# Will this change to a Trainium2 kernel pass its check?

The kernel runs 3 model parts in a row (f5, fnetb, gmlpl) on the 8 cores of one Trainium2 chip. It is written with Tile and Bass and kept as a source tree under src/, which a build step joins into one file. The check builds it, runs it in the instruction-level simulator with the race detector on, and compares the outputs with a reference. The source before the change passes.

## The change

~~~diff
--- a/src/fnetb/ffn.py
+++ b/src/fnetb/ffn.py
@@ -1,51 +1,74 @@
-from src.common import bias
-from src.common.ctx import ACT
+from src.common.ctx import ACT, ALU
 from src.common.pe import accumulate, seed, transpose
+from src.fnetb import norm, rank
 from src.fnetb.config import HALF, KD, KH, OWN, W_DOWN, W_UP
 CUTS = ((0, 8), (8, KH))
-def enter(k):
+def enter(k, n, z):
+    nc, z16, half = k.nc, k["fb.z16"], HALF // 2
+    nc.scalar.copy(out=z16[:, :half], in_=z[:, :half])
+    nc.vector.tensor_copy(out=z16[:, half:], in_=z[:, half:])
     tr = k.arena.bank("fb.x1T")[:, 0, :].rearrange("p (k t) -> p k t", t=128)
     for c in range(3):
-        transpose(k, tr[:, c, :], k["fb.xa"][:, 128 * c : 128 * c + 128])
-    out = k["fb.x1T"][:].rearrange("p (h c) t -> p h c t", h=2)
-    k.nc.vector.tensor_copy(out=out, in_=tr[:, :3, :].rearrange("p c (h t) -> p h c t", h=2))
+        transpose(k, tr[:, c, :], z16[:, 128 * c : 128 * c + 128])
+    nc.vector.bn_stats(out=k["fb.stat"][:, 0:6], in_=z)
+    for t in range(KD):
+        src, out, gain = tr[:, t % 3, OWN * (t // 3) : OWN * (t // 3) + OWN], k["fb.x1T"][:, t, :], rank.gain(k, n, t)
+        if t % 3 == 0:
+            nc.scalar.activation(out=out, in_=src, func=ACT.Copy, scale=gain)
+        else:
+            nc.vector.tensor_scalar_mul(out, src, gain)
     k.exchange.to_partner([(k["fb.y1T"][:], k["fb.x1T"][:])])
-def up(k, n, x, bank, cut):
+def at(bank, m):
+    first = OWN * (m % CUTS[0][1])
+    return bank[:, 0, first : first + OWN]
+def up(k, n, x, bank, tiles):
+    for m in tiles:
+        pairs = [(W_UP[n].view(k, t, 128 * m, 128), x[:, t, :]) for t in range(KD)]
+        accumulate(k, at(bank, m), pairs, start=m % CUTS[0][1] == 0, stop=False)
+def close(k, n, rows, scale, hid, bank, cut):
     for m in range(*cut):
-        out = bank[:, 0, OWN * (m - cut[0]) : OWN * (m - cut[0]) + OWN]
-        pairs = [(W_UP[n].view(k, t, 128 * m, 128), x[:, t, :]) for t in range(KD)]
-        last = accumulate(k, out, [bias.column(k, f"fb.up{n}", OWN, 128 * m)] + pairs)
-    return last
-def bend(k, hid, bank, cut):
-    src = bank[:, 0, : OWN * (cut[1] - cut[0])].rearrange("p (m t) -> p m t", t=OWN)
-    return k.tables.activate(hid[:, slice(*cut), :], src, ACT.Gelu_apprx_tanh)
+        k.nc.tensor.matmul(at(bank, m), lhsT=k[f"fb.rank{n}"][:, 128 * m : 128 * m + 128], rhs=rows, start=False, stop=m == cut[1] - 1)
+    count = cut[1] - cut[0]
+    shape = [128, count, OWN]
+    pre, src = (x.rearrange("p (m t) -> p m t", t=OWN) for x in (k["fb.pre"][:, : OWN * count], bank[:, 0, : OWN * count]))
+    k.nc.vector.tensor_tensor(out=pre, in0=src, in1=scale.unsqueeze(1).broadcast_to(shape), op=ALU.mult)
+    k.tables.activate(hid[:, slice(*cut), :], pre, ACT.Gelu_apprx_tanh)
 def down(k, n, hid, bank, tiles, ours=False):
     for t in tiles:
         for h in range(2):
-            done = k.nc.tensor.matmul(
-                bank[64 * h : 64 * h + 64, 0, :HALF], lhsT=hid[:, t, :], rhs=W_DOWN[n].view(k, t, HALF * h, HALF), start=t == 0 and not ours, stop=t == KH - 1 and not ours
+            k.nc.tensor.matmul(
+                bank[64 * h : 64 * h + 64, 0, :HALF], lhsT=hid[:, t, :], rhs=W_DOWN[n].view(k, t, HALF * h, HALF),
+                start=t == 0 and not ours, stop=t == KH - 1 and not ours,
             )
-    return done
-def theirs(k, n):
-    pipe, banks, total = k.pipe, [k.arena.bank("fb.hid", 2 + i) for i in range(2)], k.arena.bank("fb.theirs")
-    tiles = [k["fb.y1T"], k["fb.hidU"], k["c.idb"], k["c.bias"], *W_UP[n].tiles_of(k), *W_DOWN[n].tiles_of(k), *banks, total]
-    with pipe.section(tiles):
-        ready = []
-        for bank, cut in zip(banks, CUTS):
-            pipe.wait("act", pipe.mark("pe", up(k, n, k["fb.y1T"], bank, cut)))
-            ready.append(pipe.mark("act", bend(k, k["fb.hidU"], bank, cut)))
-        k.tables.swap(ACT.Sqrt)
-        for mark, cut in zip(ready, CUTS):
-            pipe.wait("pe", mark)
-            last = down(k, n, k["fb.hidU"], total, range(*cut))
-        pipe.mark("pe", last)
-    return total
-def run(k, n, residual):
-    for i, cut in enumerate(CUTS):
-        bank = k.arena.bank("fb.hid", i)
-        up(k, n, k["fb.x1T"], bank, cut)
-        bend(k, k["fb.hidT"], bank, cut)
-    total, give, nc = theirs(k, n), k["fb.give"], k.nc
+def run(k, n, z, send, fill):
+    nc, st, small = k.nc, k["fb.stat"], k.arena.bank("fb.small")[:, 0, :]
+    banks, mine, yours = [k.arena.bank("fb.hid", i) for i in range(4)], k["fb.x1T"], k["fb.y1T"]
+    enter(k, n, z)
+    up(k, n, mine, banks[0], range(0, 2))
+    ps = norm.meet(k)
+    up(k, n, mine, banks[0], range(2, 8))
+    sd, rs = norm.deviation(k, ps), st[:, 13:14]
+    k.tables.swap(ACT.Gelu_apprx_tanh)
+    rank.collect(k, ps[:, 0:1], sd, rs)
+    up(k, n, mine, banks[1], range(8, KH))
+    up(k, n, yours, banks[2], range(0, 3))
+    rank.turn(k, small)
+    send()
+    up(k, n, yours, banks[2], range(3, 5))
+    scale = rank.scales(k, small, k["fb.rows"][:], 0)
+    for bank, cut in zip(banks[:2], CUTS):
+        close(k, n, k["fb.rows"][:], scale, k["fb.hidT"], bank, cut)
+    norm.apply(k, z, ps, f"a{n}", rs, (k["fb.res"][:], k["fb.bb"][:, n, :]))
+    up(k, n, yours, banks[2], range(5, 8))
+    up(k, n, yours, banks[3], range(8, KH))
+    scale = rank.scales(k, small, k["fb.rowsP"][:], 1)
+    for bank, cut in zip(banks[2:], CUTS):
+        close(k, n, k["fb.rowsP"][:], scale, k["fb.hidU"], bank, cut)
+    residual = norm.split(k, "fb.res", k["fb.res"])
+    k.tables.swap(ACT.Sqrt)
+    fill()
+    total, give = k.arena.bank("fb.theirs"), k["fb.give"]
+    down(k, n, k["fb.hidU"], total, range(KH))
     for copy, cut in ((nc.scalar.copy, slice(0, 160)), (nc.vector.tensor_copy, slice(160, HALF))):
         copy(out=give[:, cut], in_=total[:, 0, cut])
     k.exchange.to_partner([(k["fb.take"][:], give[:])])
--- a/src/fnetb/norm.py
+++ b/src/fnetb/norm.py
@@ -1,24 +1,33 @@
 from src.common.ctx import ACT, ALU
-from src.common.norm import moments
 from src.common.pe import warm
-def run(k, name, z, out16, out32=None, shift=None):
-    nc, st = k.nc, k["fb.stat"]
-    moments(k, st[:, 6:8], st[:, 0:6].unsqueeze(1), [z])
-    ps = k.arena.bank("fb.moments")[:, 0, :]
+def meet(k):
+    nc, st, ps = k.nc, k["fb.stat"], k.arena.bank("fb.moments")[:, 0, :]
+    nc.vector.bn_aggr(out=st[:, 6:8], in_=st[:, 0:6].unsqueeze(1))
     nc.tensor.matmul(ps[:, 0:2], lhsT=k["c.avg"][:], rhs=st[:, 6:8], start=True, stop=True)
     nc.tensor.matmul(ps[:, 2:3], lhsT=k["c.dif"][:], rhs=st[:, 6:7], start=True, stop=True)
-    warm(k, 1.1, "fb.warm2")
+    return ps
+def deviation(k, ps):
+    nc, st = k.nc, k["fb.stat"]
     nc.scalar.activation(out=st[:, 11:12], in_=ps[:, 2:3], func=ACT.Square)
     nc.vector.tensor_scalar(out=st[:, 10:11], in0=ps[:, 1:2], scalar1=k["c.eps"][:, 0:1], scalar2=None, op0=ALU.add)
     k.tables.activate(st[:, 12:13], st[:, 11:12], ACT.Sqrt, bias=st[:, 10:11])
-    if name[0] == "a":
-        k.tables.swap(ACT.Gelu_apprx_tanh)
-    xg = k["fb.xg"]
-    nc.vector.scalar_tensor_tensor(out=xg[:], in0=z, scalar=ps[:, 0:1], in1=k[f"fb.g_{name}"][:], op0=ALU.subtract, op1=ALU.mult)
-    nc.vector.reciprocal(out=st[:, 12:13], in_=st[:, 12:13])
-    for out, add in ((out16, k[f"fb.b_{name}"][:]), (out32, shift)):
-        if out is not None:
-            nc.vector.scalar_tensor_tensor(out=out, in0=xg[:], scalar=st[:, 12:13], in1=add, op0=ALU.mult, op1=ALU.add)
+    return st[:, 12:13]
+def apply(k, z, ps, name, rs, *outs):
+    vector, xg = k.nc.vector, k["fb.xg"]
+    vector.scalar_tensor_tensor(out=xg[:], in0=z, scalar=ps[:, 0:1], in1=k[f"fb.g_{name}"][:], op0=ALU.subtract, op1=ALU.mult)
+    rs = rs() if callable(rs) else rs
+    for out, shift in outs:
+        vector.scalar_tensor_tensor(out=out, in0=xg[:], scalar=rs, in1=shift, op0=ALU.mult, op1=ALU.add)
+def second(k, n, z, *outs):
+    nc, st, name = k.nc, k["fb.stat"], f"b{n}"
+    nc.vector.bn_stats(out=st[:, 0:6], in_=z)
+    ps = meet(k)
+    warm(k, 1.1, "fb.warm2")
+    sd = deviation(k, ps)
+    def rs():
+        nc.vector.reciprocal(out=sd, in_=sd)
+        return sd
+    apply(k, z, ps, name, rs, *((out, k[f"fb.b_{name}"][:] if shift is None else shift) for out, shift in outs))
 def split(k, name, x, high=None):
     if high is None:
         high = k[f"{name}h"]
--- a/src/fnetb/plan.py
+++ b/src/fnetb/plan.py
@@ -1,5 +1,5 @@
 from src.common.arena import BF16, F32, Banks, Slot
-from src.fnetb.config import HALF, KD, KH, NORMS, OWN, W_COS, W_DOWN, W_SIN, W_UP
+from src.fnetb.config import HALF, HH, KD, KH, NORMS, OWN, W_COS, W_DOWN, W_SIN, W_UP
 SLOTS = [
     *W_COS.slots("f5.attend", "fb.mix1"),
     *W_SIN.slots("f5.attend", "fb.mix1"),
@@ -20,7 +20,20 @@
     Slot("fb.ab", (128, KD, 128), BF16, "fb.mix0", "fb.mix1"),
     Slot("fb.stat", (128, 16), F32, "fb.mix0", "fb.down1"),
     Slot("fb.xg", (128, HALF), F32, "fb.mix0", "fb.down1"),
-    Slot("fb.xa", (128, HALF), BF16, "fb.mix0", "fb.down1"),
+    Slot("fb.z16", (128, HALF), BF16, "fb.mix0", "fb.mix1"),
+    Slot("fb.arows", (4 * KD, 128), BF16, "f5.proj", "f5.hand"),
+    Slot("fb.acols", (128, 4 * KD), F32, "f5.hand", "fb.mix1"),
+    Slot("fb.mixed", (128, 2, KD, 8), BF16, "f5.hand", "fb.mix1"),
+    Slot("fb.pick", (128, 2, 8), BF16, "f5.hand", "fb.mix1"),
+    Slot("fb.mask", (8, 1), F32, "f5.front", "fb.mix1"),
+    Slot("fb.sel", (8, 128), BF16, "f5.front", "fb.up1"),
+    Slot("fb.high", (8, 512), BF16, "f5.hand", "fb.mix1"),
+    *[Slot(f"fb.rank{n}", (8, HH), BF16, first, f"fb.up{n}") for n, first in ((0, "f5.hand"), (1, "fb.mix1"))],
+    Slot("fb.s", (128, 8), BF16, "fb.mix0", "fb.up1"),
+    Slot("fb.rows", (8, OWN), BF16, "fb.mix0", "fb.up1"),
+    Slot("fb.rowsP", (8, OWN), BF16, "f5.hand", "fb.up1"),
+    Slot("fb.scales", (128, 2, OWN), F32, "fb.mix0", "fb.up1"),
+    Slot("fb.pre", (128, 512), F32, "fb.up0", "fb.up1"),
     Slot("fb.res", (128, HALF), F32, "fb.mix0", "fb.down1"),
     Slot("fb.bb", (128, 2, HALF), F32, "f5.proj", "fb.down1"),
     Slot("fb.x1T", (128, KD, OWN), BF16, "fb.mix0", "fb.up1"),
@@ -42,6 +55,9 @@
     "fb.warm2": Banks((7,)),
     "fb.x1T": Banks((6,), 1, BF16),
     "fb.hid": Banks((0, 1, 2, 7)),
+    "fb.acols": Banks((6,)),
+    "fb.rank": Banks((5, 6)),
+    "fb.small": Banks((6,)),
     "fb.ours": Banks((3,)),
     "fb.theirs": Banks((4,)),
 }
--- /dev/null
+++ b/src/fnetb/rank.py
@@ -0,0 +1,60 @@
+from src.common import bias
+from src.common.consts import band
+from src.common.ctx import ALU
+from src.common.pe import accumulate
+from src.common.rows import columns, load_rows
+from src.fnetb.config import HH, KD, OWN, W_UP
+N = 8
+def constants(k):
+    pool, mask, sel = k.nc.gpsimd, k["fb.mask"], k["fb.sel"]
+    pool.memset(mask[:], 0.0)
+    band(k.nc, mask[:], 4, -1.0)
+    pool.memset(sel[:], 1.0)
+    for base, rise in ((-5, 1), (6, -1)):
+        pool.affine_select(out=sel[:], in_=sel[:], compare_op=ALU.is_ge, fill=0.0, base=base, pattern=[[0, 128]], channel_multiplier=rise)
+def load(k):
+    for n in range(2):
+        for i, name in enumerate("gb"):
+            load_rows(k, k["fb.arows"], [(KD * (2 * n + i), k.ins[f"fnetb_{name}_a{n}"][:])], k.nc.sync)
+def gain(k, n, t):
+    at = 2 * KD * n + t
+    return k["fb.acols"][:, at : at + 1]
+def vectors(k):
+    vector, cols, mixed, pick = k.nc.vector, k["fb.acols"], k["fb.mixed"], k["fb.pick"]
+    columns(k, cols, k["fb.arows"], 4 * KD, "fb.acols")
+    vector.memset(mixed[:], 0.0)
+    vector.memset(pick[:], 0.0)
+    for n in range(2):
+        for i, (first, count) in enumerate(((0, 2), (2, 3))):
+            at = KD * (2 * n + i)
+            vector.tensor_copy(out=mixed[:, n, :, first : first + count], in_=cols[:, at : at + KD].unsqueeze(2).broadcast_to([128, KD, count]))
+        row = bias.ROWS[f"fb.up{n}"][0]
+        vector.tensor_copy(out=pick[:, n, 2:5], in_=k["c.idb"][:, row : row + 1].broadcast_to([128, 3]))
+def sums(k, n):
+    at, rank = bias.ROWS[f"fb.up{n}"][1], k[f"fb.rank{n}"]
+    for q in range(HH // 512):
+        ps, cut = k.arena.bank("fb.rank", q)[:N, 0, :], slice(512 * q, 512 * q + 512)
+        pairs = [(k["fb.mixed"][:, n, t, :], W_UP[n].view(k, t, 512 * q, 512)) for t in range(KD)]
+        accumulate(k, ps, [(k["fb.pick"][:, n, :], k["c.bias"][:, at + 512 * q : at + 512 * q + 512])] + pairs)
+        k.nc.scalar.copy(out=k["fb.high"][:], in_=ps)
+        k.nc.vector.scalar_tensor_tensor(out=rank[:, cut], in0=k["fb.high"][:], scalar=k["fb.mask"][:, 0:1], in1=ps, op0=ALU.mult, op1=ALU.add)
+def collect(k, mean, sd, rs):
+    vector, s = k.nc.vector, k["fb.s"]
+    vector.tensor_scalar_mul(s[:, 0:1], mean, -1.0)
+    vector.scalar_tensor_tensor(out=s[:, 1:2], in0=mean, scalar=-1.0, in1=s[:, 0:1], op0=ALU.mult, op1=ALU.subtract)
+    vector.tensor_copy(out=s[:, 2:5:2], in_=sd.broadcast_to([128, 2]))
+    vector.tensor_tensor(out=s[:, 3:4], in0=sd, in1=s[:, 2:3], op=ALU.subtract)
+    vector.reciprocal(out=rs, in_=sd)
+    vector.tensor_copy(out=s[:, 5:6], in_=rs)
+    vector.tensor_tensor(out=s[:, 6:7], in0=rs, in1=s[:, 5:6], op=ALU.subtract)
+    vector.memset(s[:, 7:8], 0.0)
+def turn(k, ps):
+    k.nc.tensor.matmul(ps[:N, 0:OWN], lhsT=k["fb.s"][0:OWN, :], rhs=k["c.idb"][0:OWN, 0:OWN], start=True, stop=True)
+    k.nc.vector.tensor_copy(out=k["fb.rows"][:], in_=ps[:N, 0:OWN])
+    k.exchange.to_partner([(k["fb.rowsP"][:], k["fb.rows"][:])])
+def scales(k, ps, rows, i):
+    at = ps[:, OWN * (1 + i) : OWN * (2 + i)]
+    k.nc.tensor.matmul(at, lhsT=k["fb.sel"][:], rhs=rows, start=True, stop=True)
+    k.nc.scalar.copy(out=k["fb.scales"][:, i, :], in_=at)
+    return k["fb.scales"][:, i, :]
+
--- a/src/gmlpl/inner.py
+++ b/src/gmlpl/inner.py
@@ -13,7 +13,7 @@
                 out=out[:, t, :], in0=w.view(k, t, 0, CH), scalar=column(k, "g_a0", t), in1=extra[:], op0=ALU.mult, op1=ALU.add
             )
         else:
-            vector.tensor_scalar_mul(out[:, t, :], w.view(k, t, 0, CH), column(k, "g_a0", t))
+            k.nc.scalar.activation(out=out[:, t, :], in_=w.view(k, t, 0, CH), func=ACT.Copy, scale=column(k, "g_a0", t))
 def prepare_v(k):
     nc, shift = k.nc, k["g.shift"]
     total, rest = (k.arena.bank("g.rows", i)[:, 0, :CH] for i in range(2))
--- a/src/schedule.py
+++ b/src/schedule.py
@@ -10,6 +10,7 @@
 from src.fnetb import load as fb_load
 from src.fnetb import mix as fb_mix
 from src.fnetb import norm as fb_norm
+from src.fnetb import rank
 from src.fnetb import plan as fb_plan
 from src.gmlpl import inner, outer, position
 from src.gmlpl import load as g_load
@@ -18,7 +19,7 @@
 ORDER += [f"fb.{stage}{n}" for n in range(2) for stage in ("mix", "up", "down")] + ["g.in", "g.out", "end"]
 SLOTS = consts.SLOTS + bias.SLOTS + stream.SLOTS + plan.SLOTS + fb_plan.SLOTS + g_plan.SLOTS
 BANKS = plan.BANKS | fb_plan.BANKS | g_plan.BANKS
-TAIL = ("fb.y1T", "f5.low", "fb.take", "g.x", "g.bns", "fb.out", "g.parts", "g.out")
+TAIL = ("fb.y1T", "fb.rowsP", "f5.low", "fb.take", "g.x", "g.bns", "fb.out", "g.parts", "g.out")
 ENGINES = {getattr(mybir.EngineType, name) for name in ("PE", "Activation", "DVE", "Pool", "SP")}
 def run(k):
     with k.tc.sbuf_pool(name="arena", bufs=1) as sbuf, k.tc.psum_pool(name="banks", bufs=1) as psum:
@@ -36,6 +37,7 @@
     front.run(k)
     load.second(k)
     proj.split(k)
+    rank.constants(k)
     qkv.run(k, BankRing(k.arena, "f5.ring"))
     load.biases(k)
     load.small(k)
@@ -49,6 +51,7 @@
     fb_load.up(k, 0, (2,))
     fb_load.down(k, 0)
     fb_load.vectors(k)
+    rank.load(k)
     g_load.small(k)
     k.exchange.ready(*(k[name][:] for name in ("f5.g2T", "f5.take", "fb.x0")), sends=5)
     proj.keep(k, 0, proj.gate(k, 0))
@@ -60,11 +63,12 @@
     fb_load.up(k, 1, (0, 1))
     fb_hand.enter(k)
     k.stream.pause(arrived=k["fb.x0"][0:1, 0, 0:1])
-    k.exchange.ready(*(k[name][:] for name in ("fb.y1T", "f5.side", "fb.take", "fb.x1")), sends=5)
+    k.exchange.ready(*(k[name][:] for name in ("fb.y1T", "fb.rowsP", "f5.side", "fb.take", "fb.x1")), sends=6)
+    rank.vectors(k)
     fb_mix.prepare(k)
+    rank.sums(k, 0)
     fb_load.spread(k, 0)
     position.vectors(k)
-    warm(k, 1.2, "fb.warm")
 def fnetb(k):
     own = [k["fb.first"]]
     for n in range(2):
@@ -77,29 +81,24 @@
         else:
             fb_load.down(k, 1, (4, 5))
             g_load.half(k, "u")
-        fb_norm.run(k, f"a{n}", z, k["fb.xa"][:], k["fb.res"][:], k["fb.bb"][:, n, :])
-        fb_ffn.enter(k)
-        residual = fb_norm.split(k, "fb.res", k["fb.res"])
-        hand.send_low(k) if n else hand.send_side(k)
         k.stream.pause(arrived=k["fb.y1T"][0:1, 0, 0:1])
         hand.store_next(k) if n else fb_load.down(k, 1, (2, 3))
-        inner.fold(k, "u" if n else "v")
-        z = fb_ffn.run(k, n, residual)
+        z = fb_ffn.run(k, n, z, lambda: (hand.send_low if n else hand.send_side)(k), lambda: inner.fold(k, "u" if n else "v"))
         if n == 0:
-            fb_norm.run(k, "b0", z, k["fb.x2"][:], k["fb.own"][:], k["fb.b_b0"][:])
+            fb_norm.second(k, 0, z, (k["fb.x2"][:], None), (k["fb.own"][:], None))
             fb_hand.again(k)
             own = fb_norm.split(k, "fb.own", k["fb.own"], k["fb.x2"])
             k.stream.pause(arrived=k["fb.x1"][0:1, 0, 0:1])
-            k.exchange.ready(*(k[name][:] for name in TAIL), sends=10)
-            inner.prepare_v(k)
+            k.exchange.ready(*(k[name][:] for name in TAIL), sends=11)
+            rank.sums(k, 1)
             fb_load.spread(k, 1)
-            warm(k, 1.5, "fb.warm")
         else:
-            fb_norm.run(k, "b1", z, k["fb.x2"][:])
+            fb_norm.second(k, 1, z, (k["fb.x2"][:], None))
             fb_hand.leave(k)
             k.stream.pause(arrived=k["g.x"][0:1, 0, 0:1])
             g_load.out(k)
             hand.store(k)
+            inner.prepare_v(k)
             inner.prepare_u(k)
             position.prepare(k)
             position.added(k)
~~~

## Review

The change starts the up matmuls of each fnetb layer before its first norm is applied, and adds rank.py. Its new slots and banks in fnetb/plan.py are placed by src/common/arena.py. This read asks how Slot and Banks place bytes, and what happens when lifetimes overlap.

~~~text
$ cat -n src/common/arena.py | sed -n '1,75p'
1	import random
2	from dataclasses import dataclass
3	from concourse import mybir
4	F32, BF16 = mybir.dt.float32, mybir.dt.bfloat16
5	SBUF_BYTES = 206 * 1024
6	BANK_BYTES = 2048
7	WIDTH = {F32: 4, BF16: 2}
8	@dataclass(frozen=True)
9	class Slot:
10	    name: str
11	    shape: tuple
12	    dtype: object
13	    first: str
14	    last: str
15	    @property
16	    def nbytes(self):
17	        size = WIDTH[self.dtype]
18	        for n in self.shape[1:]:
19	            size *= n
20	        return -(-size // 32) * 32
21	def pack(slots, index):
22	    at, done = {}, []
23	    for s in slots:
24	        lo, hi = index[s.first], index[s.last]
25	        spot = 0
26	        for a, b in sorted((a, b) for a, b, i, j in done if i <= hi and lo <= j):
27	            if spot + s.nbytes <= a:
28	                break
29	            spot = max(spot, b)
30	        if spot + s.nbytes > SBUF_BYTES:
31	            return None
32	        at[s.name] = spot
33	        done.append((spot, spot + s.nbytes, lo, hi))
34	    return at
35	def place(slots, order):
36	    index = {stage: i for i, stage in enumerate(order)}
37	    for i, stage in enumerate(order):
38	        live = sum(s.nbytes for s in slots if index[s.first] <= i <= index[s.last])
39	        assert live <= SBUF_BYTES, f"{stage} needs {live} bytes of {SBUF_BYTES}"
40	    for seed in range(400):
41	        noise = random.Random(seed)
42	        span = {s.name: (index[s.last] - index[s.first] + 1) * (1 + (noise.random() if seed else 0)) for s in slots}
43	        at = pack(sorted(slots, key=lambda s: (-span[s.name], -s.nbytes)), index)
44	        if at:
45	            return at
46	    raise AssertionError("no packing found: shorten the life of some slots")
47	@dataclass(frozen=True)
48	class Banks:
49	    firsts: tuple
50	    count: int = 1
51	    dtype: object = F32
52	class Arena:
53	    def __init__(self, sbuf, psum, slots, banks, order):
54	        self.sbuf, self.psum, self.banks = sbuf, psum, banks
55	        self.slots = {s.name: s for s in slots}
56	        assert len(self.slots) == len(slots), "two slots have the same name"
57	        self.at = place(slots, order)
58	        self.live = {}
59	    def __getitem__(self, name):
60	        if name not in self.live:
61	            s, flat = self.slots[name], name.replace(".", "_")
62	            self.live[name] = self.sbuf.tile(list(s.shape), s.dtype, name=flat, tag=flat, offset=self.at[name])
63	        return self.live[name]
64	    def bank(self, use, i=0):
65	        b = self.banks[use]
66	        first = b.firsts[i % len(b.firsts)]
67	        name = f"bank{first}_{b.count}_{'f' if b.dtype == F32 else 'h'}"
68	        shape = [128, b.count, BANK_BYTES // WIDTH[b.dtype]]
69	        return self.psum.tile(shape, b.dtype, name=name, tag=name, offset=first * BANK_BYTES)
70	class BankRing:
71	    def __init__(self, arena, use):
72	        self.arena, self.use, self.turn = arena, use, 0
73	    def next(self):
74	        self.turn += 1
75	        return self.arena.bank(self.use, self.turn - 1)
~~~

Slots are packed by stage lifetimes and byte sizes at arena.py lines 21 to 34. src/schedule.py gives the order in which stages are issued. This read asks where the changed calls sit among sends, pauses, loads and stage boundaries.

~~~text
$ cat -n src/schedule.py | sed -n '1,80p'
1	from concourse import mybir
2	from src.common import bias, consts, pipeline, stream
3	from src.common.arena import BF16, Arena, BankRing
4	from src.common.exchange import Exchange
5	from src.common.pe import warm
6	from src.common.tables import Tables
7	from src.f5 import attend, ffn, front, hand, load, plan, proj, qkv
8	from src.fnetb import ffn as fb_ffn
9	from src.fnetb import hand as fb_hand
10	from src.fnetb import load as fb_load
11	from src.fnetb import mix as fb_mix
12	from src.fnetb import norm as fb_norm
13	from src.fnetb import plan as fb_plan
14	from src.gmlpl import inner, outer, position
15	from src.gmlpl import load as g_load
16	from src.gmlpl import plan as g_plan
17	ORDER = ["start", "f5.front", "f5.qkv", "f5.attend", "f5.proj", "f5.up", "f5.down", "f5.hand"]
18	ORDER += [f"fb.{stage}{n}" for n in range(2) for stage in ("mix", "up", "down")] + ["g.in", "g.out", "end"]
19	SLOTS = consts.SLOTS + bias.SLOTS + stream.SLOTS + plan.SLOTS + fb_plan.SLOTS + g_plan.SLOTS
20	BANKS = plan.BANKS | fb_plan.BANKS | g_plan.BANKS
21	TAIL = ("fb.y1T", "f5.low", "fb.take", "g.x", "g.bns", "fb.out", "g.parts", "g.out")
22	ENGINES = {getattr(mybir.EngineType, name) for name in ("PE", "Activation", "DVE", "Pool", "SP")}
23	def run(k):
24	    with k.tc.sbuf_pool(name="arena", bufs=1) as sbuf, k.tc.psum_pool(name="banks", bufs=1) as psum:
25	        k.arena = Arena(sbuf, psum, SLOTS, BANKS, ORDER)
26	        k.exchange, k.stream, k.tables, k.pipe = Exchange(k.tc), stream.Stream(k), Tables(k), pipeline.Pipeline(k)
27	        with k.tc.manual_schedule(engines=ENGINES):
28	            f5(k)
29	            fnetb(k)
30	            gmlpl(k)
31	def f5(k):
32	    consts.identity(k)
33	    load.first(k)
34	    k.exchange.ready(k["f5.modrows"][:])
35	    bias.clear(k)
36	    front.run(k)
37	    load.second(k)
38	    proj.split(k)
39	    qkv.run(k, BankRing(k.arena, "f5.ring"))
40	    load.biases(k)
41	    load.small(k)
42	    fb_load.biases(k)
43	    g_load.biases(k)
44	    fb_load.rows(k)
45	    fb_load.fourier(k)
46	    fb_load.up(k, 0, (0, 1))
47	    attend.run(k)
48	    k.stream.pause(k.exchange.last)
49	    fb_load.up(k, 0, (2,))
50	    fb_load.down(k, 0)
51	    fb_load.vectors(k)
52	    g_load.small(k)
53	    k.exchange.ready(*(k[name][:] for name in ("f5.g2T", "f5.take", "fb.x0")), sends=5)
54	    proj.keep(k, 0, proj.gate(k, 0))
55	    warm(k, 1.0, "f5.warm")
56	    proj.run(k)
57	    ffn.run(k)
58	    position.mask(k)
59	    k.stream.pause(arrived=k["f5.g2T"][0:1, 0, 0:1])
60	    fb_load.up(k, 1, (0, 1))
61	    fb_hand.enter(k)
62	    k.stream.pause(arrived=k["fb.x0"][0:1, 0, 0:1])
63	    k.exchange.ready(*(k[name][:] for name in ("fb.y1T", "f5.side", "fb.take", "fb.x1")), sends=5)
64	    fb_mix.prepare(k)
65	    fb_load.spread(k, 0)
66	    position.vectors(k)
67	    warm(k, 1.2, "fb.warm")
68	def fnetb(k):
69	    own = [k["fb.first"]]
70	    for n in range(2):
71	        z = fb_mix.begin(k, own)
72	        fb_mix.run(k, n, z)
73	        if n == 0:
74	            fb_load.up(k, 1, (2,))
75	            fb_load.down(k, 1, (0, 1))
76	            g_load.half(k, "v")
77	        else:
78	            fb_load.down(k, 1, (4, 5))
79	            g_load.half(k, "u")
80	        fb_norm.run(k, f"a{n}", z, k["fb.xa"][:], k["fb.res"][:], k["fb.bb"][:, n, :])
~~~

schedule.py line 4 imports Exchange from src/common/exchange.py, where partner sends are counted. This read asks how the sends count of ready is used and which semaphores order a send with its reader.

~~~text
$ cat -n src/common/exchange.py | sed -n '1,66p'
1	import concourse.bass as bass
2	from concourse import mybir
3	from concourse.replica_groups import CoreAddress, get_dma_mask_from_physical, logical_to_physical_core_id
4	from src.common.ctx import CORES
5	from src.common.order import until
6	ALL = [list(range(CORES))]
7	ROOT = 0
8	def rank_of(arm):
9	    return arm.logical % CORES
10	def route(arm, rank):
11	    target = logical_to_physical_core_id(arm.logical - rank_of(arm) + rank, arm.node_id_4)
12	    at = CoreAddress.from_physical(target)
13	    return dict(pid=at.pnc, routing_id=at.rid, dma_engine_mask=get_dma_mask_from_physical(arm.pa.phys, target))
14	class Exchange:
15	    def __init__(self, tc):
16	        self.tc, self.block, self.cc, self.sent, self.last = tc, None, None, 0, None
17	    def ready(self, *outs, sends=1):
18	        self.block = self.tc.collective(replica_groups=ALL, shared_outs=list(outs), sems=sends)
19	        self.cc, self.sent = self.block.__enter__(), 0
20	    def _send(self, parts, how, sizes, behind=None):
21	        got, inc = self.cc.sems[self.sent], 0
22	        for out, mine, pattern in parts:
23	            inc += self.cc.remote_dma_broadcast_einops(out, mine, remote_sem=got, sizes=sizes, **{how: pattern})
24	            if behind is not None:
25	                until(self, self.cc.last_trigger.ins, behind)
26	        self.last = self.cc.last_trigger
27	        self.cc.wait_inc(got, inc, acquire=[out for out, _, _ in parts])
28	        self._next()
29	    def _next(self):
30	        self.sent += 1
31	        if self.sent == len(self.cc.sems):
32	            self.block.__exit__(None, None, None)
33	    def gather(self, parts, behind=None, **sizes):
34	        self._send(parts, "repeat", sizes, behind)
35	    def arms(self, *engines):
36	        for arm in self.tc.SwitchCoreId([getattr(mybir.EngineType, e) for e in engines], n=128):
37	            yield arm, rank_of(arm)
38	    def to_partner(self, parts):
39	        got = self.cc.sems[self.sent]
40	        for arm, rank in self.arms("Pool"):
41	            how = route(arm, rank ^ 1)
42	            assert how["dma_engine_mask"] == 0xFFFF
43	            to = dict(rid=how["routing_id"], pnc=how["pid"], write_sem=got.sem)
44	            pieces = [([bass.Src(mine)], [bass.Dst(out, **to)]) for out, mine in parts]
45	            self.cc.remote_dma_fused([bass.RemoteDMATransfer(dma_engine_mask=0xFFFF, pieces=pieces)])
46	        self.cc.wait_inc(got, 16, acquire=[out for out, _ in parts])
47	        self._next()
48	    def to_root(self, outs, parts, own=True):
49	        got = self.cc.sems[self.sent]
50	        for arm, rank in self.arms("Pool"):
51	            how = route(arm, ROOT)
52	            if own or rank != ROOT:
53	                to = dict(rid=how["routing_id"], pnc=how["pid"], write_sem=got.sem)
54	                pieces = [([bass.Src(mine)], [bass.Dst(view(rank), **to)]) for view, mine in parts]
55	                self.cc.remote_dma_fused([bass.RemoteDMATransfer(dma_engine_mask=how["dma_engine_mask"], pieces=pieces)])
56	            if rank == ROOT:
57	                base, node = arm.logical - rank, arm.node_id_4
58	                cores = [logical_to_physical_core_id(base + r, node) for r in range(CORES) if own or r != ROOT]
59	                self.cc.wait_inc(got, sum(get_dma_mask_from_physical(c, arm.pa.phys).bit_count() for c in cores), acquire=list(outs))
60	        self._next()
61	    def store(self, parts):
62	        for _, rank in self.arms("SP"):
63	            for out, in_ in parts if rank == ROOT else ():
64	                self.tc.nc.sync.dma_start(out=out, in_=in_)
65	    def scatter(self, parts, **sizes):
66	        self._send(parts, "rearrange", sizes)
~~~

Lines 38 to 47 of exchange.py give each to_partner send of a block its own semaphore with a wait of 16, and ready opens a block closed after sends. schedule.py lines 34, 53 and 63 each hold a ready call. This read asks what follows in the second half of schedule.py.

~~~text
$ cat -n src/schedule.py | sed -n '80,119p'
80	        fb_norm.run(k, f"a{n}", z, k["fb.xa"][:], k["fb.res"][:], k["fb.bb"][:, n, :])
81	        fb_ffn.enter(k)
82	        residual = fb_norm.split(k, "fb.res", k["fb.res"])
83	        hand.send_low(k) if n else hand.send_side(k)
84	        k.stream.pause(arrived=k["fb.y1T"][0:1, 0, 0:1])
85	        hand.store_next(k) if n else fb_load.down(k, 1, (2, 3))
86	        inner.fold(k, "u" if n else "v")
87	        z = fb_ffn.run(k, n, residual)
88	        if n == 0:
89	            fb_norm.run(k, "b0", z, k["fb.x2"][:], k["fb.own"][:], k["fb.b_b0"][:])
90	            fb_hand.again(k)
91	            own = fb_norm.split(k, "fb.own", k["fb.own"], k["fb.x2"])
92	            k.stream.pause(arrived=k["fb.x1"][0:1, 0, 0:1])
93	            k.exchange.ready(*(k[name][:] for name in TAIL), sends=10)
94	            inner.prepare_v(k)
95	            fb_load.spread(k, 1)
96	            warm(k, 1.5, "fb.warm")
97	        else:
98	            fb_norm.run(k, "b1", z, k["fb.x2"][:])
99	            fb_hand.leave(k)
100	            k.stream.pause(arrived=k["g.x"][0:1, 0, 0:1])
101	            g_load.out(k)
102	            hand.store(k)
103	            inner.prepare_u(k)
104	            position.prepare(k)
105	            position.added(k)
106	            warm(k, 1.2, "g.warm")
107	def gmlpl(k):
108	    inner.gate_half(k)
109	    fb_hand.send(k)
110	    k.stream.pause(arrived=k["g.bns"][0:1, 0, 0, 0:1].bitcast(BF16))
111	    fb_hand.store(k)
112	    inner.other_norm(k)
113	    outer.stats(k)
114	    inner.other_half(k)
115	    warm(k, 0.6, "g.warm2")
116	    outer.gate(k)
117	    outer.project(k)
118	    outer.residual(k)
119	    outer.finish(k)
~~~

In the new up of fnetb/ffn.py the flag start is set for the first tile of each bank alone, so later tiles of the bank depend on what start does to a bank. This search asks the docs what start means there.

~~~text
$ grep -rnE 'start=|pending|zero region|start flag|`start`|overlap|out of order|released' docs
(library or docs, not printed)
~~~

06-advanced-details.md line 154 says of the first_mm flag that on TRN2 it resets the written marks, and no data, of the target bank within the 32-partition quadrants that the matmul writes, which it then overwrites. The patch passes inner.fold as fill and moves prepare_v behind the second norm of layer 1. This read asks which slots and banks inner.fold, prepare_v and gate_half use.

~~~text
$ cat -n src/gmlpl/inner.py | sed -n '1,71p'
1	from src.common import bias
2	from src.common.ctx import ACT, ALU
3	from src.common.norm import center, moments
4	from src.common.pe import accumulate, transpose, warm
5	from src.gmlpl.config import CH, KC, KD, KX, W_U, W_V, column
6	MEAN, VAR, RS, NEG = 24, 25, 26, 27
7	def fold(k, name):
8	    vector, extra, w, out = k.nc.vector, k["g.extra"], {"v": W_V, "u": W_U}[name], k[f"g.w{name}f"]
9	    for t in range(KX):
10	        if t + KX < KD:
11	            vector.tensor_scalar_mul(extra[:], w.view(k, t + KX, 0, CH), column(k, "g_a0", t + KX))
12	            vector.scalar_tensor_tensor(
13	                out=out[:, t, :], in0=w.view(k, t, 0, CH), scalar=column(k, "g_a0", t), in1=extra[:], op0=ALU.mult, op1=ALU.add
14	            )
15	        else:
16	            vector.tensor_scalar_mul(out[:, t, :], w.view(k, t, 0, CH), column(k, "g_a0", t))
17	def prepare_v(k):
18	    nc, shift = k.nc, k["g.shift"]
19	    total, rest = (k.arena.bank("g.rows", i)[:, 0, :CH] for i in range(2))
20	    accumulate(k, rest, [(shift[:, t : t + 1].broadcast_to([128, 128]), W_V.view(k, t, 0, CH)) for t in range(KD)] + [bias.pair(k, "g.v", 128, 0, CH)])
21	    nc.scalar.copy(out=k["g.rest"][:], in_=rest)
22	    accumulate(k, total, [(k["g.ones"][:], k["g.wvf"][:, t, :]) for t in range(KX)])
23	    nc.scalar.copy(out=k["g.total"][:], in_=total)
24	def prepare_u(k):
25	    ps = k.arena.bank("g.cols")[:, 0, :KC]
26	    for m in range(KC):
27	        accumulate(k, ps[:, m : m + 1], [(W_U.view(k, t, 128 * m, 128), k["g.shift"][:, t : t + 1]) for t in range(KD)])
28	    k.nc.vector.tensor_tensor(out=k["g.bu"][:], in0=ps, in1=k["g.cols"][:, 22 : 22 + KC], op=ALU.add)
29	def flip(k, x, out, evacuate):
30	    for b in range(KX // 2):
31	        ps = k.arena.bank("g.xT", b)[:, 0, :].rearrange("p (c t) -> p c t", t=256)
32	        for c in range(2):
33	            for j in range(2):
34	                transpose(k, ps[:, c, 128 * j : 128 * j + 128], x[:, j, 256 * b + 128 * c : 256 * b + 128 * c + 128])
35	        evacuate[b](out=out[:, 2 * b : 2 * b + 2, :], in_=ps[:, :2, :])
36	def stats(k):
37	    st, x = k["g.stat"], k["g.x"]
38	    for j in range(2):
39	        raw = st[:, j, 0:18].rearrange("p (c s) -> p c s", s=6)
40	        moments(k, st[:, j, MEAN : VAR + 1], raw, [x[:, j, 0:512], x[:, j, 512:768], x[:, j, 0:256]])
41	    k.tables.activate(st[:, :, RS : RS + 1], st[:, :, VAR : VAR + 1], ACT.Sqrt, bias=k["c.eps"][:, 1:2])
42	    k.tables.swap(ACT.Gelu_apprx_tanh)
43	    k.nc.vector.reciprocal(out=st[:, :, RS : RS + 1], in_=st[:, :, RS : RS + 1])
44	    k.nc.vector.tensor_scalar_mul(st[:, :, NEG : NEG + 1], st[:, :, RS : RS + 1], -1.0)
45	def gate_half(k):
46	    nc, v, st = k.nc, k["g.v"], k["g.stat"]
47	    flip(k, k["g.x"], k["g.xT"], [nc.scalar.copy] * 3)
48	    sums = [k.arena.bank("g.v", j)[:, 0, :CH] for j in range(2)]
49	    for j, ps in enumerate(sums):
50	        accumulate(k, ps, [(k["g.xT"][:, t, 128 * j : 128 * j + 128], k["g.wvf"][:, t, :]) for t in range(KX)])
51	    warm(k, 2.4, "g.warm")
52	    stats(k)
53	    for j, ps in enumerate(sums):
54	        at = v[:, j, :]
55	        nc.vector.scalar_tensor_tensor(out=at, in0=k["g.total"][:], scalar=st[:, j, MEAN : MEAN + 1], in1=ps, op0=ALU.mult, op1=ALU.subtract)
56	        nc.vector.scalar_tensor_tensor(out=at, in0=at, scalar=st[:, j, NEG : NEG + 1], in1=k["g.rest"][:], op0=ALU.mult, op1=ALU.add)
57	        k.tables.activate(at, at, ACT.Gelu_apprx_tanh)
58	    k.tables.swap(ACT.Sqrt)
59	    for j in range(2):
60	        nc.vector.bn_stats(out=k["g.bn"][:, j, :], in_=v[:, j, :])
61	    k.exchange.gather([(k["g.bns"][:], k["g.bn"][:], "R p j s -> S p j R s")])
62	def other_norm(k):
63	    nc, st = k.nc, k["g.stat"]
64	    for j in range(2):
65	        center(k, k["g.xn"][:, j, :], k["g.x"][:, j, :], st[:, j, MEAN : MEAN + 1], st[:, j, RS : RS + 1])
66	    flip(k, k["g.xn"], k["g.hT"], [nc.scalar.copy, nc.vector.tensor_copy, nc.scalar.copy])
67	def other_half(k):
68	    for m in range(KC):
69	        ps = k.arena.bank("g.u", m)[:, 0, :256]
70	        accumulate(k, ps, [(k["g.wuf"][:, t, 128 * m : 128 * m + 128], k["g.hT"][:, t, :]) for t in range(KX)])
71	        k.tables.activate(k["g.uT"][:, m, :], ps, ACT.Gelu_apprx_tanh, bias=k["g.bu"][:, m : m + 1])
~~~

prepare_v moves from stage fb.mix1 to g.in, so the lifetimes of its slots decide. This read of gmlpl/plan.py asks where g.shift, g.rows and the v weights begin and end.

~~~text
$ cat -n src/gmlpl/plan.py | sed -n '1,52p'
1	from src.common.arena import BF16, F32, Banks, Slot
2	from src.gmlpl.config import CH, KC, KD, KX, N_ROWS, W_OUT, W_U, W_V
3	SLOTS = [
4	    *W_U.slots("fb.mix1", "g.in"),
5	    *W_V.slots("fb.mix0", "fb.mix1"),
6	    *W_OUT.slots("fb.down1", "g.out"),
7	    Slot("g.rows", (32, 128), BF16, "f5.attend", "f5.hand"),
8	    Slot("g.cols", (128, N_ROWS), F32, "f5.hand", "g.out"),
9	    Slot("g.wp", (128, 2, 256), BF16, "f5.attend", "g.in"),
10	    Slot("g.wpT", (128, 2, 256), BF16, "g.in", "g.out"),
11	    Slot("g.ones", (128, 128), BF16, "f5.hand", "g.in"),
12	    Slot("g.pos", (128, 256), F32, "g.in", "g.in"),
13	    Slot("g.add", (128, KC, 256), F32, "g.in", "g.out"),
14	    Slot("g.x", (128, 2, 768), BF16, "fb.down0", "g.out"),
15	    Slot("g.x8", (128, 2, 1024), BF16, "g.in", "g.out"),
16	    Slot("g.stat", (128, 2, 32), F32, "g.in", "g.out"),
17	    Slot("g.xn", (128, 2, 768), BF16, "g.in", "g.in"),
18	    Slot("g.xT", (128, KX, 256), BF16, "g.in", "g.in"),
19	    Slot("g.hT", (128, KX, 256), BF16, "g.in", "g.in"),
20	    Slot("g.wvf", (128, KX, CH), BF16, "fb.up0", "g.in"),
21	    Slot("g.wuf", (128, KX, CH), BF16, "fb.down1", "g.in"),
22	    Slot("g.extra", (128, CH), F32, "fb.up0", "fb.down1"),
23	    Slot("g.shift", (128, KD), BF16, "f5.hand", "g.in"),
24	    Slot("g.total", (128, CH), F32, "fb.mix1", "g.in"),
25	    Slot("g.rest", (128, CH), F32, "fb.mix1", "g.in"),
26	    Slot("g.bu", (128, KC), F32, "g.in", "g.in"),
27	    Slot("g.v", (128, 2, CH), F32, "g.in", "g.out"),
28	    Slot("g.uT", (128, KC, 256), BF16, "g.in", "g.out"),
29	    Slot("g.bn", (128, 2, 6), F32, "g.in", "g.in"),
30	    Slot("g.bns", (128, 2, 8, 6), F32, "fb.mix1", "g.out"),
31	    Slot("g.vn", (128, 2, CH), BF16, "g.in", "g.out"),
32	    Slot("g.side", (128, KC, 256), BF16, "g.out", "g.out"),
33	    Slot("g.gated", (128, KC, 256), BF16, "g.out", "g.out"),
34	    Slot("g.part", (128, 2, 1024), BF16, "g.out", "g.out"),
35	    Slot("g.parts", (128, 8, 2, 128), BF16, "fb.mix1", "g.out"),
36	    Slot("g.res", (128, 2, 128), BF16, "g.out", "g.out"),
37	    Slot("g.out", (128, 2, 1024), BF16, "fb.mix1", "end"),
38	]
39	BANKS = {
40	    "g.wpT": Banks((6,), 1, BF16),
41	    "g.cols": Banks((7,)),
42	    "g.add": Banks((3, 7)),
43	    "g.xT": Banks((0, 1, 2), 1, BF16),
44	    "g.warm": Banks((5,)),
45	    "g.warm2": Banks((4,)),
46	    "g.rows": Banks((5, 6)),
47	    "g.v": Banks((3, 4)),
48	    "g.u": Banks((5, 6, 7)),
49	    "g.side": Banks((0, 1, 2)),
50	    "g.part": Banks((3, 4, 5, 6)),
51	    "g.sum": Banks((7, 2)),
52	}
~~~

Two new hazards: schedule.py line 84 now pauses on fb.y1T before enter sends into it, and prepare_v reads W_V past fb.mix1. This read asks what pause does.

~~~text
$ cat -n src/common/stream.py | sed -n '1,20p'
1	from src.common.arena import BF16, Slot
2	from src.common.order import until
3	RING = 10
4	SLOTS = [Slot("c.tick", (1, 16), BF16, "start", "end")]
5	class Stream:
6	    def __init__(self, k):
7	        self.k, self.turn = k, 0
8	        self.sems = [k.tc.alloc_semaphore(f"load{i}") for i in range(RING)]
9	    def load(self, slot, parts, queue=None):
10	        queue = queue or self.k.nc.sync
11	        sem = self.sems[self.turn % RING]
12	        self.turn += 1
13	        with self.k.tc.tile_critical(done={(sem, 16 * len(parts)): [self.k[slot]]}):
14	            for out, in_ in parts:
15	                queue.dma_start(out=out, in_=in_).then_inc(sem, 16)
16	    def pause(self, sent=None, arrived=None):
17	        source = self.k["c.zero"][0:1, 0:1] if arrived is None else arrived
18	        tick = self.k.nc.sync.dma_start(out=self.k["c.tick"][:, 0 : source.free_size()], in_=source)
19	        if sent is not None:
20	            until(self.k, tick.ins, sent)
~~~

pause takes an arrived view, and whether a read of a shared tile ahead of its acquire is ordered is open. This search asks where lib/concourse/tile.py handles shared_outs, acquire and wait_inc.

~~~text
$ grep -rnE 'shared_outs|acquire|def wait_inc|def collective|unwritten|never written|uninit' lib/concourse/tile.py
(library or docs, not printed)
~~~

pause reads its arrived view by a DMA on the SP queue, with no wait of its own, so its order with an arrival has to come from elsewhere. The earlier search pointed to tile.py lines 727 to 801 for wait_inc and acquire. This read asks what wait_inc orders with earlier and later accesses of the acquired tile.

~~~text
$ cat -n lib/concourse/tile.py | sed -n '725,803p'
(library or docs, not printed)
~~~

By tile.py lines 739 to 742 an access of an acquired buffer that comes later on the same core is held until the data has arrived, as are some other writes; a pause ahead of enter is earlier. The effect of a read of an unwritten tile or of an unordered remote write must be known. This search asks how the library reports reads of unwritten bytes.

~~~text
$ grep -rnE '[Uu]ninitiali[sz]ed|[Uu]nwritten|never (been )?written|before (it was|being|any) writ|read.{0,30}not written|RaceCondition|StaleRead|no writer|without a (prior )?write' lib/concourse
(library or docs, not printed)
~~~

The pause on fb.y1T stands ahead of enter. That search listed timeline_sim.py line 176, which names check_uninitialized_reads with the value True. This read of its lines near 280 asks how that check is set.

~~~text
$ cat -n lib/concourse/timeline_sim.py | sed -n '270,310p'
(library or docs, not printed)
~~~

The lines near timeline_sim.py 287 show that the check of uninitialized reads is an executor option, and line 176 makes True the default in the configuration of timeline_sim.py. Open: what exactly the simulator calls a read of bytes of an earlier slot, and the packed offset of W_V. The run is to show whether the pause on fb.y1T fails as a bad read.

## Verdict

1. The change moves enter, and with it to_partner into fb.y1T, from schedule.py line 81 into ffn.run. The pause on fb.y1T, line 84, stays in place and now precedes it.
2. Before, wait_inc at exchange.py line 46 acquired fb.y1T ahead of the pause. tile.py lines 740 to 741 make later reads wait for the arrival.
3. Now stream.py line 18 issues an SP DMA that reads fb.y1T without that wait. In layer 0 fb.y1T is likely still unwritten by any partner, and its bytes likely hold an earlier slot. In layer 1 the read is likely unordered with the partner's write, so a data race is the second candidate.
4. Start flags: by 06-advanced-details.md line 154 the first matmul of a group resets the marks of its bank in the 32-partition quadrants written, and up writes all 128 partitions; up starts once per bank and close stops at its end. Closed.
5. Sends: each layer-0 and tail block gains one send and one name; the sends go from 5 to 6 and from 10 to 11. Closed for the counts.
6. prepare_v now reads W_V after fb.mix1, where gmlpl/plan.py line 5 ends it. Offsets were not computed; open, with deadlock possible if g.wuf shares its bytes.
7. The early pause weighs most: likely a bad read.

Forecast: bad read.

## The check

~~~text
tile_stack_f5_fnetb_gmlpl.py: 41 modules, 1666 lines
E   concourse.bass_interp.WorkerFailure: Worker process crashed during simulation: 1 (exit code 1), 2 (exit code 1), 3 (exit code 1), 4 (exit code 1), 5 (exit code 1), 6 (exit code 1), 7 (exit code 1)
E   Worker 1 raised RuntimeError: Attempt to read data for sbuf tensor fb_y1T_1829 (id: 115) accessed memory that's potentially conflicting with
E     - f5_give_1493 (debug: Some(OpDebugInfo(OpDebugInfoData { op_name: None, tensorizer_id: None, filename: Some("tile_stack_f5_fnetb_gmlpl.py"), lineno: Some(92), bass_funcname: Some("common_arena__Arena.__getitem__"), kernel_name: Some("test_tile_stack_f5_fnetb_gmlpl:timed_kernel"), 
E    [len(self.mem_ids) = 201]
E   caused by RuntimeError: in instruction I-2019: OpDebugInfo(OpDebugInfoData { op_name: None, tensorizer_id: None, filename: Some("tile_stack_f5_fnetb_gmlpl.py"), lineno: Some(321), bass_funcname: Some("common_stream__Stream.pause"), kernel_name: Some("test_tile_stack_f5_fnetb_gmlpl:timed_kernel"), 
E   (The other workers' errors are in this exception's `raised`, and on stderr.)
1 failed
~~~

## Finding the cause

The check did fail as a bad read: worker 1 read fb_y1T in Stream.pause and met bytes last written through f5_give. This read of src/f5/hand.py asks whether store_next needs the sends of send_side and send_low ahead of it.

~~~text
$ cat -n src/f5/hand.py | sed -n '1,11p'
1	def store_next(k):
2	    k.exchange.store([(k.outs[0].rearrange("(j p) c -> p j c", p=128)[:, 2:6, 0:768], k["fb.x0"][:])])
3	def send_side(k):
4	    y, side = k["f5.y"], k["f5.side"]
5	    k.exchange.to_root([side[:]], [(lambda r, j=j: side[16 * r : 16 * r + 16, j, :], y[16 * j : 16 * j + 16, 768:1024]) for j in range(4)])
6	def send_low(k):
7	    y, low = k["f5.y"], k["f5.low"]
8	    k.exchange.to_root([low[:]], [(lambda r, j=j: low[16 * r : 16 * r + 16, j, :], y[64 + 16 * j : 80 + 16 * j, :]) for j in range(2)])
9	def store(k):
10	    out = k.outs[0].rearrange("(j p) c -> p j c", p=128)
11	    k.exchange.store([(out[:, 2:6, 768:1024], k["f5.side"][:]), (out[:, 0:2, :], k["f5.low"][:])])
~~~

The loads that follow the pause may need care when they move. This read of src/fnetb/load.py asks how down loads its tiles (2, 3).

~~~text
$ cat -n src/fnetb/load.py | sed -n '1,32p'
1	from src.common import bias
2	from src.common.ctx import ALU
3	from src.fnetb.config import HALF, NORMS, W_COS, W_DOWN, W_SIN, W_UP
4	def fourier(k):
5	    W_COS.load(k, k.ins["fnetb_cos_d"])
6	    W_SIN.load(k, k.ins["fnetb_sin_d"])
7	def up(k, n, which=None):
8	    W_UP[n].load(k, k.ins[f"fnetb_w_m{n}up"], which)
9	def down(k, n, which=None):
10	    W_DOWN[n].load(k, k.ins[f"fnetb_w_m{n}down"], which)
11	def rows(k):
12	    for c, name in enumerate(("cos", "sin")):
13	        k.nc.gpsimd.dma_start(out=k["fb.ct"][64 * c : 64 * c + 64, :], in_=k.own_rows(k.ins[f"fnetb_{name}_t"], 0, 4))
14	def biases(k):
15	    for n in range(2):
16	        bias.load(k, f"fb.up{n}", 1 + n, 0, k.ins[f"fnetb_b_m{n}up"][:], k.nc.gpsimd)
17	VECTORS = [[f"g_a{n}", f"b_a{n}", f"g_b{n}", f"b_b{n}", f"bdown{n}"] for n in range(2)]
18	def vectors(k):
19	    for i, name in enumerate(sum(VECTORS, [])):
20	        vec = k.ins[f"fnetb_b_m{name[-1]}down" if name.startswith("bdown") else f"fnetb_{name}"]
21	        k.nc.sync.dma_start(out=k["fb.vec"][:, i, :], in_=vec.rearrange("(h c) -> h c", h=2))
22	def spread(k, n):
23	    nc = k.nc
24	    for i, name in enumerate(VECTORS[n]):
25	        ps = k.arena.bank("fb.spread", i)[:, 0, :HALF]
26	        nc.tensor.matmul(ps, lhsT=k["c.half"][:], rhs=k["fb.vec"][:, 5 * n + i, :], start=True, stop=True)
27	        if name.startswith("bdown"):
28	            nc.vector.tensor_tensor(out=k["fb.bb"][:, n, :], in0=ps, in1=k[f"fb.b_a{n}"][:], op=ALU.add)
29	        elif i % 2:
30	            nc.vector.tensor_copy(out=k[f"fb.{name}"][:], in_=ps)
31	        else:
32	            nc.scalar.copy(out=k[f"fb.{name}"][:], in_=ps)
~~~

The patch goes into the changed schedule.py. This search asks for its lines near the pauses and the call of fb_ffn.run.

~~~text
$ grep -rnE 'pause|store_next|fb_ffn|send_low|fold|prepare_v' src/schedule.py
8:from src.fnetb import ffn as fb_ffn
50:    k.stream.pause(k.exchange.last)
62:    k.stream.pause(arrived=k["f5.g2T"][0:1, 0, 0:1])
65:    k.stream.pause(arrived=k["fb.x0"][0:1, 0, 0:1])
84:        k.stream.pause(arrived=k["fb.y1T"][0:1, 0, 0:1])
85:        hand.store_next(k) if n else fb_load.down(k, 1, (2, 3))
86:        z = fb_ffn.run(k, n, z, lambda: (hand.send_low if n else hand.send_side)(k), lambda: inner.fold(k, "u" if n else "v"))
91:            k.stream.pause(arrived=k["fb.x1"][0:1, 0, 0:1])
98:            k.stream.pause(arrived=k["g.x"][0:1, 0, 0:1])
101:            inner.prepare_v(k)
109:    k.stream.pause(arrived=k["g.bns"][0:1, 0, 0, 0:1].bitcast(BF16))
~~~

The printed message gives the error text of worker 1 alone and lists workers 1 to 7 as crashed. This search of check.log asks whether other workers name another tensor or another instruction.

~~~text
$ grep -rnE 'raised RuntimeError|Attempt to read|conflicting|bass_funcname: Some\("common_stream|Error:' check.log
17:RuntimeError: in instruction I-2019: OpDebugInfo(OpDebugInfoData { op_name: None, tensorizer_id: None, filename: Some("tile_stack_f5_fnetb_gmlpl.py"), lineno: Some(321), bass_funcname: Some("common_stream__Stream.pause"), kernel_name: Some("test_tile_stack_f5_fnetb_gmlpl:timed_kern
33:RuntimeError: Attempt to read data for sbuf tensor fb_y1T_1829 (id: 115) accessed memory that's potentially conflicting with
37:RuntimeError: in instruction I-2019: OpDebugInfo(OpDebugInfoData { op_name: None, tensorizer_id: None, filename: Some("tile_stack_f5_fnetb_gmlpl.py"), lineno: Some(321), bass_funcname: Some("common_stream__Stream.pause"), kernel_name: Some("test_tile_stack_f5_fnetb_gmlpl:timed_kern
53:RuntimeError: Attempt to read data for sbuf tensor fb_y1T_1829 (id: 115) accessed memory that's potentially conflicting with
57:RuntimeError: in instruction I-2019: OpDebugInfo(OpDebugInfoData { op_name: None, tensorizer_id: None, filename: Some("tile_stack_f5_fnetb_gmlpl.py"), lineno: Some(321), bass_funcname: Some("common_stream__Stream.pause"), kernel_name: Some("test_tile_stack_f5_fnetb_gmlpl:timed_kern
73:RuntimeError: Attempt to read data for sbuf tensor fb_y1T_1829 (id: 115) accessed memory that's potentially conflicting with
77:RuntimeError: in instruction I-2019: OpDebugInfo(OpDebugInfoData { op_name: None, tensorizer_id: None, filename: Some("tile_stack_f5_fnetb_gmlpl.py"), lineno: Some(321), bass_funcname: Some("common_stream__Stream.pause"), kernel_name: Some("test_tile_stack_f5_fnetb_gmlpl:timed_kern
93:RuntimeError: Attempt to read data for sbuf tensor fb_y1T_1829 (id: 115) accessed memory that's potentially conflicting with
97:RuntimeError: in instruction I-2019: OpDebugInfo(OpDebugInfoData { op_name: None, tensorizer_id: None, filename: Some("tile_stack_f5_fnetb_gmlpl.py"), lineno: Some(321), bass_funcname: Some("common_stream__Stream.pause"), kernel_name: Some("test_tile_stack_f5_fnetb_gmlpl:timed_kern
113:RuntimeError: Attempt to read data for sbuf tensor fb_y1T_1829 (id: 115) accessed memory that's potentially conflicting with
117:RuntimeError: in instruction I-2019: OpDebugInfo(OpDebugInfoData { op_name: None, tensorizer_id: None, filename: Some("tile_stack_f5_fnetb_gmlpl.py"), lineno: Some(321), bass_funcname: Some("common_stream__Stream.pause"), kernel_name: Some("test_tile_stack_f5_fnetb_gmlpl:timed_ker
133:RuntimeError: Attempt to read data for sbuf tensor fb_y1T_1829 (id: 115) accessed memory that's potentially conflicting with
[cut]
~~~

f5/hand.py line 2 stores fb.x0, so store_next needs neither send; fnetb/load.py line 10 loads W_DOWN in a given order. Each tensor message that the search printed names fb_y1T, and each instruction message names Stream.pause. This run is to show whether a pause after the arrival cures the read.

The message names fb_y1T, read by instruction I-2019 of Stream.pause, on bytes last written through f5_give. schedule.py line 84 issues that pause, an SP DMA at stream.py line 18. The change moved enter, with to_partner into fb.y1T, from schedule.py into ffn.run, which line 86 calls after the pause. wait_inc at exchange.py line 46 makes later reads of the acquired tile wait for the arrival; the pause is now an earlier read, so it runs without that wait, while the bytes still hold f5_give. Before the change enter stood ahead of the pause. The patch moves the pause, and the store or load behind it, into the send step of ffn.run, where it follows enter, rank.turn and the side or low send; the old order too had the pause behind enter and that send.

~~~diff
--- a/src/schedule.py
+++ b/src/schedule.py
@@ -81,9 +81,11 @@
         else:
             fb_load.down(k, 1, (4, 5))
             g_load.half(k, "u")
-        k.stream.pause(arrived=k["fb.y1T"][0:1, 0, 0:1])
-        hand.store_next(k) if n else fb_load.down(k, 1, (2, 3))
-        z = fb_ffn.run(k, n, z, lambda: (hand.send_low if n else hand.send_side)(k), lambda: inner.fold(k, "u" if n else "v"))
+        def send():
+            hand.send_low(k) if n else hand.send_side(k)
+            k.stream.pause(arrived=k["fb.y1T"][0:1, 0, 0:1])
+            hand.store_next(k) if n else fb_load.down(k, 1, (2, 3))
+        z = fb_ffn.run(k, n, z, send, lambda: inner.fold(k, "u" if n else "v"))
         if n == 0:
             fb_norm.second(k, 0, z, (k["fb.x2"][:], None), (k["fb.own"][:], None))
             fb_hand.again(k)
~~~

The read of fb_y1T in Stream.pause should no longer fail, since the pause then waits for the arrival in both layers. A pass is likely; the late read of W_V by prepare_v is the remaining doubt, and a second failure could come from there.

~~~text
tile_stack_f5_fnetb_gmlpl.py: 41 modules, 1668 lines
Relative error of output 0 in the simulator: 2.510e-03
Relative error of output 1 in the simulator: 4.193e-03
Relative error of output 2 in the simulator: 5.779e-03
1 passed
~~~

## Why

The change moved enter, and with it the to_partner send into fb.y1T, from src/schedule.py into ffn.run, but left the pause on fb.y1T ahead of that call. The pause is a DMA on the sync queue that reads fb.y1T (stream.py line 18). In each layer it now stood in the program before that layer's wait_inc at exchange.py line 46, which acquires fb.y1T. Worker 1 failed in Stream.pause: its read of fb_y1T met bytes last written through f5_give. With the pause moved into the send step, behind enter, the check passed. The patch moved the store or load after the pause as well, so the runs do not isolate the pause's move.

In these runs the pause on fb.y1T failed ahead of the layer's exchange that acquires that tile, and held behind it.

Read before the verdict: src/common/arena.py:1-75, src/schedule.py:1-80, src/common/exchange.py:1-66, src/schedule.py:80-119, src/gmlpl/inner.py:1-71, src/gmlpl/plan.py:1-52, src/common/stream.py:1-20, lib/concourse/tile.py:725-803, lib/concourse/timeline_sim.py:270-310.
